# Will this change to a Trainium2 kernel pass its check?

The kernel runs 3 model parts in a row (dcn, ernie, nllbd) on the 8 cores of one Trainium2 chip. It is written with Tile and Bass and kept as a source tree under src/, which a build step joins into one file. The check builds it, runs it in the instruction-level simulator with the race detector on, and compares the outputs with a reference. The source before the change passes.

## The change

~~~diff
--- a/src/common/stream.py
+++ b/src/common/stream.py
@@ -2,7 +2,7 @@
 from concourse import mybir
 from src.common.dims import spans
 RING = 12
-PACKET = 16
+PACKET = 1 << 18
 @dataclass(frozen=True)
 class Load:
     slot: str
@@ -39,11 +39,8 @@
 def packets(out, src) -> list:
     if out.shape[0] != 128 or len(out.shape) < 3:
         return [(out, src)]
-    run = src.ap[-1][1]
-    outer = out.shape[1]
-    each = max(1, out.free_size() // outer // run) * 128 // 16
-    step = max(1, PACKET // each)
-    return [(out[:, a : a + n], src[:, a : a + n]) for a, n in spans(outer, step)]
+    step = max(1, PACKET * out.shape[1] // out.nbytes())
+    return [(out[:, a : a + n], src[:, a : a + n]) for a, n in spans(out.shape[1], step)]
 def whole(slot: str, source, after: str = "") -> Load:
     return Load(slot, ((lambda tile: tile[:], source),), after)
 def blocks(slot: str, name: str, k_tiles: int, first: int, width: int, row: int = 0) -> Load:
--- a/src/common/weave.py
+++ b/src/common/weave.py
@@ -1,6 +1,7 @@
 LEAST_GAP = 0.9
 TAIL = 0.4
 DENSE = 0.85
+SLACK = 1.3
 class Clock:
     def __init__(self):
         self.now = 0.0
@@ -11,7 +12,7 @@
     more = True
     for busy, gap in long:
         clock.now += busy
-        end = clock.now + gap
+        end = clock.now + gap * SLACK
         while more and gap >= LEAST_GAP and max(clock.now, fill_ready) < end - TAIL:
             clock.now = max(clock.now, fill_ready)
             unit = next(fill, None)
--- a/src/ernie/plan.py
+++ b/src/ernie/plan.py
@@ -4,7 +4,7 @@
 from src.common.vectors import Group
 from src.ernie import rope
 from src.ernie.config import A, ALL_HEADS, B, BLOCKS, HEADS, HIDDEN, MINE, TOKENS
-GROUPS = [Group("ernie.cols", "turned", {"ernie_g_a": D, "ernie_g_m": D}, "dcn.in", "dcn.c0", "ernie.o.a")]
+GROUPS = [Group("ernie.cols", "turned", {"ernie_g_a": D, "ernie_g_m": D}, "dcn.c2", "ernie.norm", "ernie.o.a")]
 KH = HIDDEN // P
 def chunk_slots(c) -> list[Slot]:
     at = lambda name: f"ernie.{name}.{c.name}"
@@ -51,10 +51,10 @@
         Slot("ernie.wg", (P, KD, HIDDEN), BF16, "dcn.c2", "ernie.up.b"),
         Slot("ernie.wu", (P, KD, HIDDEN), BF16, "dcn.c2", "ernie.up.b"),
         Slot("ernie.wd", (P, KH, D), BF16, "dcn.c2", last),
-        Slot("ernie.cs", (P, 2, BLOCKS, 64), BF16, "dcn.in", "dcn.d2"),
-        Slot("ernie.cs2", (P, 2, BLOCKS, 64, 2), BF16, "dcn.in", "dcn.d2"),
-        Slot("ernie.cosT", (P, TOKENS), BF16, "dcn.in", qkv),
-        Slot("ernie.sinT", (P, TOKENS), BF16, "dcn.in", qkv),
+        Slot("ernie.cs", (P, 2, BLOCKS, 64), BF16, "dcn.c2", "ernie.norm"),
+        Slot("ernie.cs2", (P, 2, BLOCKS, 64, 2), BF16, "ernie.norm", "ernie.norm"),
+        Slot("ernie.cosT", (P, TOKENS), BF16, "ernie.norm", qkv),
+        Slot("ernie.sinT", (P, TOKENS), BF16, "ernie.norm", qkv),
         Slot("ernie.y0T", (P, KD, MINE), BF16, "ernie.norm", "ernie.o.b"),
         Slot("ernie.junk", (P, HALF), BF16, "dcn.c2", "dcn.c2"),
         Slot("ernie.ss", (P, 2), F32, "dcn.c2", "ernie.norm"),
--- a/src/nllbd/plan.py
+++ b/src/nllbd/plan.py
@@ -4,7 +4,7 @@
 from src.common.vectors import Group
 from src.nllbd.config import ALL_HIDDEN, HEADS, HIDDEN, MEM_BLOCKS, MEMORY, TOKENS
 GROUPS = [
-    Group("nllbd.turned", "turned", {f"nllbd_b_{n}": P for n in ("q", "k", "cq", "ck")}, "dcn.in", "dcn.c0", "nllbd.cq"),
+    Group("nllbd.turned", "turned", {f"nllbd_b_{n}": P for n in ("q", "k", "cq", "ck")}, "dcn.c2", "ernie.norm", "nllbd.cq"),
     Group(
         "nllbd.direct", "direct", {**{f"nllbd_{v}_{n}": D for n in "acm" for v in "gb"}, "nllbd_b_up": HIDDEN}, "ernie.qkv.a", "ernie.up.a", "nllbd.up"
     ),
--- a/src/plan.py
+++ b/src/plan.py
@@ -5,16 +5,16 @@
 from src.ernie import plan as ernie
 from src.nllbd import plan as nllbd
 LONG = [
-    ("dcn.in", 0, 8), ("dcn.c0", 8, 13), ("dcn.d1", 12, 22), ("dcn.c1", 21, 27), ("dcn.d2", 26, 36), ("dcn.d3", 35, 40),
-    ("dcn.c2", 39, 52), ("ernie.norm", 52, 60), ("ernie.qkv.a", 60, 66), ("ernie.attn.a", 66, 72), ("ernie.o.a", 72, 85),
-    ("ernie.up.a", 85, 92), ("ernie.down.a", 92, 102), ("ernie.out.a", 102, 104), ("nllbd.in", 104, 114),
-    ("nllbd.qkv", 114, 116), ("nllbd.attn", 116, 123), ("nllbd.o", 123, 127), ("nllbd.cq", 127, 132),
-    ("nllbd.cattn", 132, 140), ("nllbd.co", 140, 145), ("nllbd.up", 145, 157), ("nllbd.down", 157, 159),
-    ("nllbd.out", 159, 164), ("end", 190, 200),
+    ("dcn.in", 0, 8), ("dcn.c0", 8, 13), ("dcn.d1", 12, 22), ("dcn.c1", 21, 27), ("dcn.d2", 26, 36),
+    ("dcn.d3", 35, 40), ("dcn.c2", 39, 52), ("ernie.norm", 51, 67), ("ernie.qkv.a", 64, 73),
+    ("ernie.attn.a", 70, 82), ("ernie.o.a", 79, 100), ("ernie.up.a", 97, 108), ("ernie.down.a", 106, 122),
+    ("ernie.out.a", 119, 124), ("nllbd.in", 121, 140), ("nllbd.qkv", 137, 142), ("nllbd.attn", 138, 152),
+    ("nllbd.o", 150, 157), ("nllbd.cq", 154, 165), ("nllbd.cattn", 162, 176), ("nllbd.co", 173, 181),
+    ("nllbd.up", 178, 200), ("nllbd.down", 197, 202), ("nllbd.out", 199, 212), ("end", 209, 212),
 ]
 FILL = [
-    ("ernie.qkv.b", 66, 90), ("ernie.attn.b", 80, 120), ("nllbd.mem", 94, 140), ("ernie.o.b", 110, 150),
-    ("ernie.up.b", 140, 180), ("ernie.down.b", 160, 194), ("ernie.out.b", 180, 198), ("end.fill", 190, 200),
+    ("ernie.qkv.b", 74, 93), ("ernie.attn.b", 90, 149), ("nllbd.mem", 146, 149), ("ernie.o.b", 134, 165),
+    ("ernie.up.b", 162, 185), ("ernie.down.b", 182, 209), ("ernie.out.b", 206, 212), ("end.fill", 209, 212),
 ]
 STAGES = [Stage(*s) for s in LONG] + [Stage(*s, fills=True) for s in FILL]
 FIRST, LAST = "dcn.in", "end"
@@ -29,8 +29,8 @@
     held = lambda event, *groups: [replace(load, after=event) for group in groups for load in group]
     return [
         *d["c0"], *d["cols"],
-        *held("dcn.x", d["d1"][:1]), *d["d1"][1:], *n["vectors"][:1], *e["cols"], *e["rope"], *d["c1"], *d["d2"], *d["d3"], *e["heads"],
-        *d["rows"], *d["c2"], *e["out"][:2],
+        *held("dcn.x", d["d1"][:1]), *d["d1"][1:], *d["c1"], *d["d2"], *d["d3"], *d["rows"], *d["c2"],
+        *e["cols"], *e["heads"], *e["rope"], *n["vectors"][:1], *e["out"][:2],
         *held("ernie.hT.a", e["out"][2:], n["vectors"][1:]),
         *held("ernie.mix.a", e["up"]),
         *held("ernie.h2T.a", e["down"], n["memory"], n["narrow"]),
--- a/src/schedule.py
+++ b/src/schedule.py
@@ -14,7 +14,7 @@
 from src.nllbd import enter as nllbd_enter
 from src.nllbd import leave as nllbd_leave
 from src.nllbd import mlp as nllbd_mlp
-OUTPUTS = {"out0": 8, "out1.a": A.count, "out1.b": B.count}
+OUTPUTS = {"out0": 8, "out1.a": A.count} | {f"out1.b{j}": 1 for j in range(B.count)}
 def run(tc, ins, outs) -> None:
     with tc.sbuf_pool(name="sbuf", bufs=1) as sbuf, tc.psum_pool(name="psum", bufs=1) as psum, tc.manual_schedule():
         kit = Kit(tc, ins, outs, sbuf, psum, plan.STAGES, plan.slots(), plan.loads())
@@ -38,17 +38,12 @@
     cross.run(kit, 0, kit.ring(0, 2))
     kit.enter("dcn.d1")
     deep.first(kit, kit.ring(2, 4))
-    kit.vec.turn("nllbd.turned", kit.ring(6, 1))
-    kit.vec.turn("ernie.cols", kit.ring(7, 1))
     kit.enter("dcn.c1")
     cross.run(kit, 1, kit.ring(0, 2))
     kit.enter("dcn.d2")
     deep.second(kit, kit.ring(2, 2))
-    rope.tables(kit, kit.ring(6, 2))
     kit.enter("dcn.d3")
     sums = deep.last(kit, kit.ring(4, 4))
-    for name in ("wq", "wk", "wv"):
-        scale_rows(kit, kit.sb(f"ernie.{name}"), 8, "ernie_g_a")
     kit.enter("dcn.c2")
     tail.cross(kit, kit.ring(0, 4))
     tail.norm(kit)
@@ -61,6 +56,11 @@
         kit.enter(name)
         yield from chain
     yield from stage("ernie.norm", ernie_enter.run(kit, kit.ring(0, 4)))
+    kit.vec.turn("ernie.cols", kit.ring(6, 1))
+    for name in ("wk", "wq", "wv"):
+        scale_rows(kit, kit.sb(f"ernie.{name}"), 8, "ernie_g_a")
+    rope.tables(kit, kit.ring(2, 2))
+    kit.vec.turn("nllbd.turned", kit.ring(7, 1))
     yield from landed("ernie.hT.all.a")
     kit.net.window(12.0)
     yield from stage("ernie.qkv.a", qkv.run(kit, kit.ring(4, 4), A))
@@ -126,7 +126,11 @@
     yield from landed("ernie.part.in.b")
     yield from stage("ernie.out.b", ernie_leave.run(kit, most, B))
     kit.enter("end.fill")
-    y1 = outputs.Output(kit, "out1.b", 1, B.cols.start, B.count, kit.sb("ernie.y.b"))
-    y1.own()
-    y1.finish()
+    y1 = [outputs.Output(kit, f"out1.b{j}", 1, B.cols.start + 128 * j, 1, kit.sb("ernie.y.b")[16 * j : 16 * j + 16, :]) for j in range(B.count)]
+    for part in y1:
+        part.send(1)
+    for part in y1:
+        part.own()
+    for part in y1:
+        part.finish()
 
~~~

## Review

The diff moves Ernie table and vector work from the DCN stages to after ernie.norm, reworks stage times, splits out1.b and changes how packets are sized. Which files make up src/, so that the code behind each of these changes can be found?

~~~text
$ wc -l src/*
    1 src/NAME
  206 src/build.py
   89 src/common/arena.py
   30 src/common/consts.py
   19 src/common/dims.py
   77 src/common/exchange.py
   34 src/common/kit.py
   44 src/common/mm.py
   41 src/common/norms.py
   28 src/common/outputs.py
   10 src/common/softmax.py
   55 src/common/stream.py
   56 src/common/vectors.py
   28 src/common/weave.py
    7 src/dcn/config.py
   24 src/dcn/cross.py
   43 src/dcn/deep.py
   24 src/dcn/enter.py
   10 src/dcn/pairs.py
   65 src/dcn/plan.py
   36 src/dcn/tail.py
   60 src/ernie/attention.py
   30 src/ernie/config.py
   24 src/ernie/enter.py
   17 src/ernie/leave.py
   32 src/ernie/mlp.py
   22 src/ernie/oproj.py
   76 src/ernie/plan.py
   31 src/ernie/qkv.py
   28 src/ernie/rope.py
   18 src/main.py
   33 src/nllbd/attend.py
   10 src/nllbd/config.py
    9 src/nllbd/enter.py
    7 src/nllbd/leave.py
   23 src/nllbd/memory.py
   18 src/nllbd/mlp.py
   25 src/nllbd/narrow.py
   63 src/nllbd/plan.py
   15 src/nllbd/residual.py
   39 src/plan.py
  131 src/schedule.py
 1638 total
~~~

The listing showed 42 files, with src/schedule.py at 131 lines and src/common/outputs.py at 28. In what order does src/schedule.py run the stages, chains and output parts before the change?

~~~text
$ cat -n src/schedule.py | sed -n '1,80p'
1	from src import plan
2	from src.common import consts, exchange, outputs
3	from src.common.kit import Kit
4	from src.common.mm import scale_rows, warm
5	from src.common.vectors import Vectors
6	from src.common.weave import weave
7	from src.dcn import cross, deep, tail
8	from src.dcn import enter as dcn_enter
9	from src.ernie import attention, mlp, oproj, qkv, rope
10	from src.ernie import enter as ernie_enter
11	from src.ernie import leave as ernie_leave
12	from src.ernie.config import A, B
13	from src.nllbd import attend, memory, narrow, residual
14	from src.nllbd import enter as nllbd_enter
15	from src.nllbd import leave as nllbd_leave
16	from src.nllbd import mlp as nllbd_mlp
17	OUTPUTS = {"out0": 8, "out1.a": A.count, "out1.b": B.count}
18	def run(tc, ins, outs) -> None:
19	    with tc.sbuf_pool(name="sbuf", bufs=1) as sbuf, tc.psum_pool(name="psum", bufs=1) as psum, tc.manual_schedule():
20	        kit = Kit(tc, ins, outs, sbuf, psum, plan.STAGES, plan.slots(), plan.loads())
21	        kit.vec = Vectors(kit, plan.GROUPS)
22	        landings = {name: kit.sb(name)[:] for name in plan.LANDINGS}
23	        landings |= {name: outputs.landing(kit, name, blocks) for name, blocks in OUTPUTS.items()}
24	        with exchange.opened(kit, landings) as kit.net:
25	            dcn(kit)
26	            weave(kit.clock, long_chain(kit), filling_chain(kit), lambda us: warm(kit, us), kit.end_long)
27	            print("CLOCK", [(n, round(t, 1)) for n, t in kit.log], "end", round(kit.clock.now, 1))
28	        kit.enter("end")
29	def dcn(kit) -> None:
30	    consts.make(kit)
31	    dcn_enter.load(kit)
32	    kit.enter("dcn.in")
33	    warm(kit, 5.0)
34	    dcn_enter.turned(kit, kit.ring(1, 4))
35	    warm(kit, 1.0)
36	    kit.vec.turn("dcn.cols", kit.ring(1, 1))
37	    kit.enter("dcn.c0")
38	    cross.run(kit, 0, kit.ring(0, 2))
39	    kit.enter("dcn.d1")
40	    deep.first(kit, kit.ring(2, 4))
41	    kit.vec.turn("nllbd.turned", kit.ring(6, 1))
42	    kit.vec.turn("ernie.cols", kit.ring(7, 1))
43	    kit.enter("dcn.c1")
44	    cross.run(kit, 1, kit.ring(0, 2))
45	    kit.enter("dcn.d2")
46	    deep.second(kit, kit.ring(2, 2))
47	    rope.tables(kit, kit.ring(6, 2))
48	    kit.enter("dcn.d3")
49	    sums = deep.last(kit, kit.ring(4, 4))
50	    for name in ("wq", "wk", "wv"):
51	        scale_rows(kit, kit.sb(f"ernie.{name}"), 8, "ernie_g_a")
52	    kit.enter("dcn.c2")
53	    tail.cross(kit, kit.ring(0, 4))
54	    tail.norm(kit)
55	    tail.finish(kit, sums)
56	def long_chain(kit):
57	    high, landed = kit.ring(6, 2), kit.net.landed
58	    y0 = outputs.Output(kit, "out0", 0, 0, OUTPUTS["out0"], kit.sb("dcn.y"))
59	    y1 = outputs.Output(kit, "out1.a", 1, A.cols.start, A.count, kit.sb("ernie.y.a"))
60	    def stage(name: str, chain):
61	        kit.enter(name)
62	        yield from chain
63	    yield from stage("ernie.norm", ernie_enter.run(kit, kit.ring(0, 4)))
64	    yield from landed("ernie.hT.all.a")
65	    kit.net.window(12.0)
66	    yield from stage("ernie.qkv.a", qkv.run(kit, kit.ring(4, 4), A))
67	    yield from stage("ernie.attn.a", attention.attend(kit, A, kit.ring(4, 2), kit.ring(6, 1), kit.ring(7, 1)))
68	    y0.send(1)
69	    yield from landed("ernie.mix.in.a")
70	    kit.net.window(8.0)
71	    yield from stage("ernie.o.a", oproj.run(kit, high, A))
72	    y0.send(2)
73	    for name in ("wg", "wu"):
74	        scale_rows(kit, kit.sb(f"ernie.{name}"), 8, "ernie_g_m")
75	    kit.vec.cast("nllbd.direct")
76	    yield from landed("ernie.h2T.all.a")
77	    kit.net.window(12.0)
78	    yield from stage("ernie.up.a", mlp.up(kit, high, A))
79	    yield from stage("ernie.down.a", mlp.down(kit, high, A))
80	    y0.own()
~~~

The listing showed src/schedule.py at 131 lines, of which the diff touches the end. How do the filling stages run there and where does the out1.b output finish?

~~~text
$ cat -n src/schedule.py | sed -n '80,131p'
80	    y0.own()
81	    yield from landed("ernie.part.in.a")
82	    yield from stage("ernie.out.a", ernie_leave.run(kit, high, A))
83	    yield from stage("nllbd.in", nllbd_enter.run(kit))
84	    y0.send(2)
85	    yield from landed("nllbd.in")
86	    kit.net.window(13.0)
87	    yield 0.0, 1.5
88	    yield from narrow.norm(kit, high, kit.sb("nllbd.in"), "a")
89	    yield from stage("nllbd.qkv", narrow.qkv(kit, high))
90	    yield from stage("nllbd.attn", attend.own(kit, high))
91	    y0.send(2)
92	    yield from landed("nllbd.mix.own")
93	    kit.net.window(18.0)
94	    yield from stage("nllbd.o", residual.run(kit, high, "o", kit.sb("nllbd.in")))
95	    yield from stage("nllbd.cq", narrow.norm(kit, high, kit.sb("nllbd.x"), "c"))
96	    yield from narrow.cross_q(kit, high)
97	    yield from stage("nllbd.cattn", attend.cross(kit, high))
98	    y0.send(1)
99	    y1.send(1)
100	    yield from landed("nllbd.mix.cross")
101	    kit.net.window(14.0)
102	    yield from stage("nllbd.co", residual.run(kit, high, "co", kit.sb("nllbd.x")))
103	    yield from stage("nllbd.up", narrow.norm(kit, high, kit.sb("nllbd.x"), "m"))
104	    yield from nllbd_mlp.up(kit, high)
105	    y0.finish()
106	    y1.own()
107	    y1.finish()
108	    yield from landed("nllbd.hid.all")
109	    kit.net.window(99.0)
110	    yield from stage("nllbd.down", nllbd_mlp.down(kit, high))
111	    yield from stage("nllbd.out", nllbd_leave.run(kit))
112	def filling_chain(kit):
113	    low, most, landed = kit.ring(0, 4), kit.ring(0, 5), kit.net.landed
114	    def stage(name: str, chain):
115	        kit.enter(name)
116	        yield from chain
117	    yield from landed("ernie.hT.all.b")
118	    yield from stage("ernie.qkv.b", qkv.run(kit, low, B))
119	    yield from stage("ernie.attn.b", attention.attend(kit, B, kit.ring(0, 4), kit.ring(4, 1), kit.ring(5, 1)))
120	    yield from landed("ernie.mix.in.b")
121	    yield from stage("ernie.o.b", oproj.run(kit, most, B))
122	    yield from stage("nllbd.mem", memory.run(kit, low))
123	    yield from landed("ernie.h2T.all.b")
124	    yield from stage("ernie.up.b", mlp.up(kit, most, B))
125	    yield from stage("ernie.down.b", mlp.down(kit, most, B))
126	    yield from landed("ernie.part.in.b")
127	    yield from stage("ernie.out.b", ernie_leave.run(kit, most, B))
128	    kit.enter("end.fill")
129	    y1 = outputs.Output(kit, "out1.b", 1, B.cols.start, B.count, kit.sb("ernie.y.b"))
130	    y1.own()
131	    y1.finish()
~~~

The listing showed src/common/outputs.py at 28 lines, and the diff calls Output, send, own and finish there. Which partitions and queues does an output part use?

~~~text
$ cat -n src/common/outputs.py | sed -n '1,28p'
1	from concourse import mybir
2	from src.common.dims import BF16, CORES, D
3	SP = mybir.EngineType.SP
4	SHARE = 16
5	def landing(kit, name: str, blocks: int):
6	    return kit.nc.dram_tensor(name.replace(".", "_"), [CORES, blocks * SHARE, D], BF16)[:, :, :]
7	class Output:
8	    def __init__(self, kit, name: str, index: int, first: int, blocks: int, rows):
9	        self.kit, self.name, self.blocks, self.rows, self.sent = kit, name, blocks, rows, 0
10	        self.pieces = 0
11	        out = kit.outs[index][first : first + blocks * 128, :]
12	        self.out = out.rearrange("(b r q) d -> r b q d", b=blocks, q=SHARE)
13	    def send(self, blocks: int) -> None:
14	        a, n = self.sent, min(blocks, self.blocks - self.sent)
15	        if n:
16	            self.kit.net.to_first(self.name, lambda out, rank: out[rank, a * SHARE : (a + n) * SHARE], self.rows[a * SHARE : (a + n) * SHARE, :])
17	            self.sent, self.pieces = a + n, self.pieces + 1
18	    def own(self) -> None:
19	        for b in range(self.blocks):
20	            self.kit.nc.sync.dma_start(out=self.out[0, b], in_=self.rows[b * SHARE : (b + 1) * SHARE, :])
21	    def finish(self) -> None:
22	        kit, land = self.kit, self.kit.net.landings[self.name]
23	        self.send(self.blocks)
24	        kit.net.end_first(self.name, self.pieces)
25	        for arm in kit.tc.SwitchCoreId([SP]):
26	            if arm.logical % CORES == 0:
27	                for r in range(1, CORES):
28	                    kit.nc.sync.dma_start(out=self.out[r], in_=land[r].rearrange("(b q) d -> b q d", q=SHARE))
~~~

The listing showed src/common/arena.py at 89 lines. How are slots placed from the stage spans that the diff rewrites, and what keeps a slot apart from another tenant of its bytes?

~~~text
$ cat -n src/common/arena.py | sed -n '1,80p'
1	from dataclasses import dataclass
2	from src.common.dims import BANK, BANKS, P, size_of
3	ALIGN = 32
4	MARGIN = 2.0
5	OVERLAP = 4.0
6	@dataclass(frozen=True)
7	class Stage:
8	    name: str
9	    start: float
10	    end: float
11	    fills: bool = False
12	@dataclass(frozen=True)
13	class Slot:
14	    name: str
15	    shape: tuple
16	    dtype: object
17	    born: str
18	    dies: str
19	    copies: int = 1
20	    @property
21	    def stride(self) -> int:
22	        n = size_of(self.dtype)
23	        for d in self.shape[1:]:
24	            n *= d
25	        return -(-n // ALIGN) * ALIGN
26	    @property
27	    def nbytes(self) -> int:
28	        return self.stride * self.copies
29	def place(slots: list[Slot], stages: list[Stage]) -> tuple[dict[str, int], int]:
30	    at = {s.name: (i, s) for i, s in enumerate(stages)}
31	    life = {}
32	    for s in slots:
33	        (a, born), (b, dies) = at[s.born], at[s.dies]
34	        assert s.name not in life and born.start <= dies.end, s.name
35	        life[s.name] = (a, born, b, dies)
36	    def before(x, y) -> bool:
37	        (_, _, end, dies), (start, born, _, _) = x, y
38	        if dies.fills == born.fills:
39	            return end < start and dies.end <= born.start + OVERLAP
40	        return dies.end + MARGIN <= born.start
41	    def apart(x, y) -> bool:
42	        return before(x, y) or before(y, x)
43	    done: list[tuple[int, int, tuple]] = []
44	    offsets = {}
45	    for slot in sorted(slots, key=lambda s: (-s.nbytes, life[s.name][0], life[s.name][2])):
46	        mine = life[slot.name]
47	        busy = sorted((lo, hi) for lo, hi, other in done if not apart(mine, other))
48	        start = 0
49	        for lo, hi in busy:
50	            if start + slot.nbytes <= lo:
51	                break
52	            start = max(start, hi)
53	        offsets[slot.name] = start
54	        done.append((start, start + slot.nbytes, mine))
55	    return offsets, max(hi for _, hi, _ in done)
56	class Ring:
57	    def __init__(self, arena: "Arena", first: int, count: int):
58	        assert first + count <= BANKS
59	        self.arena, self.first, self.count, self.turn = arena, first, count, 0
60	    def next(self, shape, dtype, name: str = "ps"):
61	        nbytes = size_of(dtype)
62	        for d in shape[1:]:
63	            nbytes *= d
64	        wide = -(-nbytes // BANK)
65	        if self.turn % self.count + wide > self.count:
66	            self.turn = 0
67	        bank = self.first + self.turn % self.count
68	        self.turn = (self.turn + wide) % self.count
69	        return self.arena.bank(bank, shape, dtype, name)
70	class Arena:
71	    def __init__(self, sbuf, psum, slots: list[Slot], stages: list[Stage], limit: int):
72	        self.sbuf, self.psum = sbuf, psum
73	        self.slots = {s.name: s for s in slots}
74	        self.offsets, self.total = place(slots, stages)
75	        assert self.total <= limit, f"the plan takes {self.total} bytes of a partition, {limit} are there"
76	        self.tiles: dict[tuple[str, int], object] = {}
77	    def sb(self, name: str, copy: int = 0):
78	        slot = self.slots[name]
79	        copy %= slot.copies
80	        if (name, copy) not in self.tiles:
~~~

The diff changes PACKET, packets and the load order. How does src/common/stream.py issue the loads, on which queue and with which semaphores and waits?

~~~text
$ cat -n src/common/stream.py | sed -n '1,55p'
1	from dataclasses import dataclass
2	from concourse import mybir
3	from src.common.dims import spans
4	RING = 12
5	PACKET = 16
6	@dataclass(frozen=True)
7	class Load:
8	    slot: str
9	    parts: tuple
10	    after: str = ""
11	class Stream:
12	    def __init__(self, kit, loads: list[Load]):
13	        self.kit, self.waiting, self.count = kit, list(loads), 0
14	        self.sems = [kit.tc.alloc_semaphore(f"stream{i}") for i in range(RING)]
15	        self.seen: dict[str, object] = {}
16	    def pump(self) -> None:
17	        kit = self.kit
18	        while self.waiting:
19	            load = self.waiting[0]
20	            if not kit.born(load.slot) or (load.after and load.after not in self.seen):
21	                return
22	            self.waiting.pop(0)
23	            self.issue(load)
24	    def issue(self, load: Load) -> None:
25	        kit, tile, sem = self.kit, self.kit.sb(load.slot), self.sems[self.count % RING]
26	        self.count += 1
27	        parts = [(part(tile), source(kit)) for part, source in load.parts]
28	        parts = [piece for out, src in parts for piece in packets(out, src)]
29	        with kit.tc.tile_critical(name=load.slot.replace(".", "_"), done={(sem, 16 * len(parts)): [tile]}):
30	            for out, src in parts:
31	                kit.nc.sync.dma_start(out=out, in_=src).then_inc(sem, 16)
32	            section = kit.tc.active_crit_inst
33	        if load.after and self.seen[load.after]:
34	            sync = mybir.DependencyInfo(mybir.DependencyClass.Sync, mybir.DependencyReason.DATA)
35	            kit.tc.add_manual_dep(section, self.seen[load.after], sync, reason="load held back for an exchange")
36	    def event(self, name: str, inst=None) -> None:
37	        self.seen[name] = inst.ins.name if inst is not None else ""
38	        self.pump()
39	def packets(out, src) -> list:
40	    if out.shape[0] != 128 or len(out.shape) < 3:
41	        return [(out, src)]
42	    run = src.ap[-1][1]
43	    outer = out.shape[1]
44	    each = max(1, out.free_size() // outer // run) * 128 // 16
45	    step = max(1, PACKET // each)
46	    return [(out[:, a : a + n], src[:, a : a + n]) for a, n in spans(outer, step)]
47	def whole(slot: str, source, after: str = "") -> Load:
48	    return Load(slot, ((lambda tile: tile[:], source),), after)
49	def blocks(slot: str, name: str, k_tiles: int, first: int, width: int, row: int = 0) -> Load:
50	    def source(kit):
51	        rows = kit.ins[name][row : row + k_tiles * 128, first : first + width]
52	        return rows.rearrange("(k p) n -> p k n", p=128)
53	    return whole(slot, source)
54	def runs(slot: str, name: str) -> Load:
55	    return whole(slot, lambda kit: kit.ins[name].rearrange("(p k) n -> p k n", p=128))
~~~

src/schedule.py showed net.landed and net.window, and src/common/outputs.py to_first and end_first. How does src/common/exchange.py allocate and count the semaphores that the new out1.b parts would use?

~~~text
$ cat -n src/common/exchange.py | sed -n '1,77p'
1	from contextlib import contextmanager
2	from concourse import mybir
3	from concourse.libnrt import get_dma_mask_from_physical
4	from concourse.replica_groups import PhysicalAddress, logical_to_physical_core_id
5	from src.common.dims import CORES, GROUPS
6	POOL = mybir.EngineType.Pool
7	FIXED, RATE = 3.4, 0.12e6
8	ALL_ENGINES = 16
9	def address(arm, rank: int):
10	    logical = arm.logical - arm.logical % CORES + rank
11	    return PhysicalAddress.from_phys(logical_to_physical_core_id(logical, arm.node_id_4), node_id=arm.node_id_4)
12	def target(arm, rank: int) -> dict:
13	    pa = address(arm, rank)
14	    return {"pid": pa.pnc, "routing_id": pa.rid, "dma_engine_mask": get_dma_mask_from_physical(arm.pa.phys, pa.phys)}
15	def incoming(arm, rank: int) -> int:
16	    return get_dma_mask_from_physical(address(arm, rank).phys, arm.pa.phys).bit_count()
17	class Exchange:
18	    def __init__(self, kit, cc, landings: dict):
19	        self.kit, self.cc, self.landings = kit, cc, landings
20	        self.sem = dict(zip(landings, cc.sems, strict=True))
21	        self.arrival: dict[str, float] = {}
22	        self.rings_free, self.window_end = 0.0, 0.0
23	        self.deferred: list = []
24	    def window(self, microseconds: float) -> None:
25	        self.window_end = self.kit.clock.now + microseconds
26	        self._send_deferred()
27	    def _fits(self, name: str) -> bool:
28	        start = max(self.kit.clock.now, self.rings_free)
29	        return self.kit.long_done or start + self.landings[name].nbytes() / RATE < self.window_end
30	    def _send_deferred(self) -> None:
31	        while self.deferred and self._fits(self.deferred[0][0]):
32	            name, src, form = self.deferred.pop(0)
33	            self._broadcast(name, src, False, **form)
34	    def _broadcast(self, name: str, src, fill: bool, **form) -> None:
35	        if fill:
36	            self.deferred.append((name, src, form))
37	            self._send_deferred()
38	            return
39	        out, sem = self.landings[name], self.sem[name]
40	        inc = self.cc.remote_dma_broadcast_einops(out, src, remote_sem=sem, **form)
41	        self.cc.wait_inc(sem, inc, acquire=[out])
42	        start = max(self.kit.clock.now, self.rings_free)
43	        self.rings_free = start + out.nbytes() / RATE
44	        self.arrival[name] = self.rings_free + FIXED
45	    def gather(self, name: str, src, pattern: str, sizes=None, fill: bool = False) -> None:
46	        self._broadcast(name, src, fill, repeat=pattern, sizes=sizes)
47	    def scatter(self, name: str, src, pattern: str, sizes=None, fill: bool = False) -> None:
48	        self._broadcast(name, src, fill, rearrange=pattern, sizes=sizes)
49	    def landed(self, name: str):
50	        while name not in self.arrival:
51	            self._send_deferred()
52	            assert name in self.arrival or not self.kit.long_done, f"{name} is never sent"
53	            if name not in self.arrival:
54	                yield 0.0, 1.0
55	        yield from self.kit.clock.until(self.arrival[name])
56	    def swap_pairs(self, name: str, pieces: list) -> None:
57	        out, sem = self.landings[name], self.sem[name]
58	        for arm in self.kit.tc.SwitchCoreId([POOL]):
59	            for piece, src in pieces:
60	                self.cc.remote_dma(piece(out), src, remote_sem=sem, **target(arm, arm.logical % CORES ^ 1))
61	        self.cc.wait_inc(sem, ALL_ENGINES * len(pieces), acquire=[out])
62	    def to_first(self, name: str, piece, src) -> None:
63	        out, sem = self.landings[name], self.sem[name]
64	        for arm in self.kit.tc.SwitchCoreId([POOL]):
65	            rank = arm.logical % CORES
66	            if rank:
67	                self.cc.remote_dma(piece(out, rank), src, remote_sem=sem, **target(arm, 0))
68	        self.rings_free = max(self.kit.clock.now, self.rings_free) + (CORES - 1) * src.nbytes() / RATE
69	    def end_first(self, name: str, pieces: int) -> None:
70	        out, sem = self.landings[name], self.sem[name]
71	        for arm in self.kit.tc.SwitchCoreId([POOL]):
72	            if arm.logical % CORES == 0:
73	                self.cc.wait_inc(sem, pieces * sum(incoming(arm, r) for r in range(1, CORES)), acquire=[out])
74	@contextmanager
75	def opened(kit, landings: dict):
76	    with kit.tc.collective(replica_groups=GROUPS, shared_outs=list(landings.values()), sems=len(landings)) as cc:
77	        yield Exchange(kit, cc, landings)
~~~

The diff adds a SLACK factor to the weave. How does src/common/weave.py interleave the chains, and which order does a longer gap change?

~~~text
$ cat -n src/common/weave.py | sed -n '1,28p'
1	LEAST_GAP = 0.9
2	TAIL = 0.4
3	DENSE = 0.85
4	class Clock:
5	    def __init__(self):
6	        self.now = 0.0
7	    def until(self, when: float):
8	        yield 0.0, max(0.0, when - self.now)
9	def weave(clock: Clock, long, fill, warm, at_end) -> None:
10	    fill_ready = 0.0
11	    more = True
12	    for busy, gap in long:
13	        clock.now += busy
14	        end = clock.now + gap
15	        while more and gap >= LEAST_GAP and max(clock.now, fill_ready) < end - TAIL:
16	            clock.now = max(clock.now, fill_ready)
17	            unit = next(fill, None)
18	            more = unit is not None
19	            if more:
20	                clock.now += unit[0]
21	                fill_ready = clock.now + unit[1]
22	        if end - clock.now > 0.15:
23	            warm((end - clock.now) * DENSE)
24	        clock.now = max(clock.now, end)
25	    at_end()
26	    for busy, gap in fill:
27	        clock.now += busy + gap
28	        warm(gap * DENSE)
~~~

The diff moves the first NLLB group to dcn.c2. Which slots in src/nllbd/plan.py live and die in nllbd.mem, and which loads fill them?

~~~text
$ cat -n src/nllbd/plan.py | sed -n '1,63p'
1	from src.common.arena import Slot
2	from src.common.dims import BF16, CORES, D, F32, KD, P
3	from src.common.stream import blocks, runs, whole
4	from src.common.vectors import Group
5	from src.nllbd.config import ALL_HIDDEN, HEADS, HIDDEN, MEM_BLOCKS, MEMORY, TOKENS
6	GROUPS = [
7	    Group("nllbd.turned", "turned", {f"nllbd_b_{n}": P for n in ("q", "k", "cq", "ck")}, "dcn.in", "dcn.c0", "nllbd.cq"),
8	    Group(
9	        "nllbd.direct", "direct", {**{f"nllbd_{v}_{n}": D for n in "acm" for v in "gb"}, "nllbd_b_up": HIDDEN}, "ernie.qkv.a", "ernie.up.a", "nllbd.up"
10	    ),
11	    Group("nllbd.rows", "row", {"nllbd_b_cv": P, "nllbd_b_v": P, "nllbd_b_o": D, "nllbd_b_co": D, "nllbd_b_down": P}, "ernie.qkv.a", "", "nllbd.down"),
12	]
13	KH = HIDDEN // P
14	def slots() -> list[Slot]:
15	    narrow = {"wq": "qkv", "wk": "qkv", "wv": "qkv", "wcq": "cq", "wck": "mem", "wcv": "mem"}
16	    return [Slot(f"nllbd.{n}", (P, KD, P), BF16, "ernie.o.a" if last != "mem" else "ernie.up.a", f"nllbd.{last}") for n, last in narrow.items()] + [
17	        Slot("nllbd.wo", (P, KD, D), BF16, "nllbd.in", "nllbd.o"),
18	        Slot("nllbd.wco", (P, KD, D), BF16, "nllbd.o", "nllbd.co"),
19	        Slot("nllbd.wup", (P, KD, HIDDEN), BF16, "nllbd.in", "nllbd.up"),
20	        Slot("nllbd.wd", (P, CORES, KH, P), BF16, "nllbd.o", "nllbd.down"),
21	        Slot("nllbd.mem", (P, MEM_BLOCKS, D), BF16, "ernie.up.a", "nllbd.mem"),
22	        Slot("nllbd.memT", (P, KD, MEMORY), BF16, "nllbd.mem", "nllbd.mem"),
23	        Slot("nllbd.ckT", (P, MEMORY), BF16, "nllbd.mem", "nllbd.cattn"),
24	        Slot("nllbd.cv", (P, MEM_BLOCKS, P), BF16, "nllbd.mem", "nllbd.cattn"),
25	        Slot("nllbd.x", (TOKENS, D), F32, "nllbd.o", "nllbd.out"),
26	        Slot("nllbd.stat", (TOKENS, 2, 6), F32, "nllbd.in", "nllbd.up"),
27	        Slot("nllbd.mv", (TOKENS, 2), F32, "nllbd.in", "nllbd.up"),
28	        Slot("nllbd.rstd", (TOKENS, 1), F32, "nllbd.in", "nllbd.up"),
29	        Slot("nllbd.h", (TOKENS, D), BF16, "nllbd.in", "nllbd.up"),
30	        Slot("nllbd.hT", (P, KD, TOKENS), BF16, "nllbd.in", "nllbd.up"),
31	        Slot("nllbd.qT", (P, TOKENS), BF16, "nllbd.qkv", "nllbd.cattn"),
32	        Slot("nllbd.kT", (P, TOKENS), BF16, "nllbd.qkv", "nllbd.attn"),
33	        Slot("nllbd.v", (TOKENS, P), BF16, "nllbd.qkv", "nllbd.attn"),
34	        Slot("nllbd.p", (TOKENS, HEADS, MEMORY), BF16, "nllbd.attn", "nllbd.cattn"),
35	        Slot("nllbd.pT", (P, HEADS, MEM_BLOCKS, TOKENS), BF16, "nllbd.attn", "nllbd.cattn"),
36	        Slot("nllbd.sm", (TOKENS, 3, HEADS), F32, "nllbd.attn", "nllbd.cattn"),
37	        Slot("nllbd.mix", (P, TOKENS), BF16, "nllbd.attn", "nllbd.cattn"),
38	        Slot("nllbd.hidT", (P, KH, TOKENS), BF16, "nllbd.up", "nllbd.up"),
39	        Slot("nllbd.last", (TOKENS, P), BF16, "nllbd.down", "nllbd.out"),
40	        Slot("nllbd.y", (TOKENS, D), BF16, "nllbd.out", "nllbd.out"),
41	    ]
42	def landings(born: str) -> list[Slot]:
43	    return [
44	        Slot("nllbd.in", (P, D), BF16, born, "nllbd.o"),
45	        Slot("nllbd.mix.own", (P, CORES, TOKENS), BF16, born, "nllbd.o"),
46	        Slot("nllbd.mix.cross", (P, CORES, TOKENS), BF16, born, "nllbd.co"),
47	        Slot("nllbd.hid.all", (P, CORES, KH, TOKENS), BF16, born, "nllbd.down"),
48	        Slot("nllbd.last.all", (TOKENS, CORES, P), BF16, born, "nllbd.out"),
49	    ]
50	def loads():
51	    wd = lambda kit: kit.ins["nllbd_w_down"].rearrange("(r p c) n -> p r c n", p=P, c=KH)
52	    mem = lambda kit: kit.ins["nllbd_mem"].rearrange("(b p) d -> p b d", p=P)
53	    assert ALL_HIDDEN == CORES * HIDDEN
54	    memory = [runs("nllbd.wck", "nllbd_w_ck"), runs("nllbd.wcv", "nllbd_w_cv"), whole("nllbd.mem", mem)]
55	    narrow = [runs(f"nllbd.w{n}", f"nllbd_w_{n}") for n in ("q", "k", "v", "cq")]
56	    return {
57	        "vectors": [g.load() for g in GROUPS],
58	        "memory": memory,
59	        "narrow": narrow,
60	        "own": [blocks("nllbd.wo", "nllbd_w_o", KD, 0, D)],
61	        "cross": [blocks("nllbd.wco", "nllbd_w_co", KD, 0, D)],
62	        "mlp": [runs("nllbd.wup", "nllbd_w_up"), whole("nllbd.wd", wd)],
63	    }
~~~

src/schedule.py line 63 runs ernie_enter.run before the lines where the diff puts the vector turns and tables. What does it read, gather and yield, and can the filling chain start before the tables exist?

~~~text
$ cat -n src/ernie/enter.py | sed -n '1,24p'
1	from src.common.dims import ALU, BF16, D, KD, P
2	from src.common.mm import busy, turn
3	from src.common.norms import root, spread
4	from src.ernie.config import A, B, EPS, MINE
5	def run(kit, ring):
6	    nc, y, yT, rstd, ss = kit.nc, kit.sb("dcn.y"), kit.sb("ernie.y0T"), kit.sb("ernie.rstd"), kit.sb("ernie.ss")
7	    own = P - MINE
8	    for half in range(2):
9	        ps = ring.next((P, 4, P), BF16)
10	        for i in range(4):
11	            k = half * 4 + i
12	            turn(kit, ps[:, i, :], y[:, k * P : (k + 1) * P], P)
13	        copy = nc.vector.tensor_copy if half else nc.scalar.copy
14	        copy(out=yT[:, half * 4 : half * 4 + 4, :], in_=ps[:, :, own:])
15	    nc.vector.tensor_tensor(out=ss[:, 0:1], in0=ss[:, 0:1], in1=ss[:, 1:2], op=ALU.add)
16	    nc.vector.tensor_scalar(out=ss[:, 0:1], in0=ss[:, 0:1], scalar1=1.0 / D, scalar2=EPS, op0=ALU.mult, op1=ALU.add)
17	    root(kit, ss[:, 0:1], P)
18	    yield busy(8, P), 1.0
19	    yield from spread(kit, ring, ss[:, 0:1], kit.sb("ernie.diag")[:], rstd[:], slice(own, P))
20	    for c in (A, B):
21	        hT = kit.sb(f"ernie.hT.{c.name}")
22	        over = rstd[:, c.mine].unsqueeze(1).broadcast_to([P, KD, c.share])
23	        nc.vector.tensor_tensor(out=hT[:], in0=yT[:, :, c.mine], in1=over, op=ALU.mult)
24	        kit.net.gather(f"ernie.hT.all.{c.name}", hT[:], "R p k t -> S p R k t")
~~~

The filling chain runs memory.run after ernie.o.b at src/schedule.py line 122. Which slots and columns does src/nllbd/memory.py touch, and what are its planned units?

~~~text
$ cat -n src/nllbd/memory.py | sed -n '1,23p'
1	from src.common.dims import ALU, BF16, F32, KD, P
2	from src.common.mm import accumulate, busy, turn
3	from src.nllbd.config import MEM_BLOCKS, MEMORY
4	def run(kit, ring):
5	    nc, mem, memT = kit.nc, kit.sb("nllbd.mem"), kit.sb("nllbd.memT")
6	    for b in range(MEM_BLOCKS):
7	        apart = mem[:, b, :].rearrange("t (p k) -> t k p", k=KD)
8	        ps = ring.next((P, KD, P), BF16)
9	        for k in range(KD):
10	            turn(kit, ps[:, k, :], apart[:, k, :], P)
11	        copy = nc.vector.tensor_copy if b % 2 else nc.scalar.copy
12	        copy(out=memT[:, :, b * P : (b + 1) * P], in_=ps[:])
13	        yield busy(KD, P), 0.0
14	    ps = ring.next((P, MEMORY), F32)
15	    accumulate(nc, ps[:], [(kit.sb("nllbd.wck")[:, k, :], memT[:, k, :]) for k in range(KD)])
16	    nc.vector.tensor_scalar(out=kit.sb("nllbd.ckT")[:], in0=ps[:], scalar1=kit.vec.col("nllbd_b_ck", 0), scalar2=None, op0=ALU.add)
17	    yield busy(KD, MEMORY), 0.0
18	    ps = ring.next((P, MEM_BLOCKS, P), F32)
19	    for b in range(MEM_BLOCKS):
20	        pairs = [(kit.sb("ones")[:1, :], kit.vec.row("nllbd_b_cv", 0, P))]
21	        accumulate(nc, ps[:, b, :], pairs + [(memT[:, k, b * P : (b + 1) * P], kit.sb("nllbd.wcv")[:, k, :]) for k in range(KD)])
22	    nc.scalar.copy(out=kit.sb("nllbd.cv")[:], in_=ps[:])
23	    yield busy(MEM_BLOCKS * (KD + 1), P), 0.0
~~~

src/nllbd/memory.py line 16 reads nllbd_b_ck, a column of nllbd.turned, inside the filling chain. Still open is the filling chain's timing against the spans. It hangs on the busy terms and gaps of the long chain, the yields of the filling units and, for sends held back, the windows. How does src/nllbd/attend.py read ckT, which yields does it make, and does it depend on nllbd.mem?

~~~text
$ cat -n src/nllbd/attend.py | sed -n '1,33p'
1	from src.common.dims import BF16, F32, HALF, P
2	from src.common.mm import busy, turn
3	from src.common.softmax import normalise
4	from src.nllbd.config import DIM, HEADS, MEM_BLOCKS, TOKENS
5	def heads(kit, ring, keys, values, sizes: list[int], landing: str):
6	    nc, width, causal, blocks = kit.nc, sum(sizes), landing == "nllbd.mix.own", range(len(sizes))
7	    channels = [slice(head * DIM, (head + 1) * DIM) for head in range(HEADS)]
8	    probs, pT = kit.sb("nllbd.p")[:, :, :width], kit.sb("nllbd.pT")
9	    both = ring.next((TOKENS, HEADS, HALF), F32)
10	    for head, ch in enumerate(channels):
11	        ps = both[:, head, :width]
12	        nc.tensor.matmul(ps, lhsT=kit.sb("nllbd.qT")[ch, :], rhs=keys[ch, :], start=True, stop=not causal)
13	        if causal:
14	            nc.tensor.matmul(ps, lhsT=kit.sb("ident")[:TOKENS, :TOKENS], rhs=kit.sb("mask")[:TOKENS, :TOKENS], start=False, stop=True)
15	    normalise(kit, both[:, :, :width], probs, kit.sb("nllbd.sm"))
16	    yield busy(2, width), 2.6
17	    back = ring.next((P, HEADS, len(sizes), TOKENS), BF16)
18	    for head in range(HEADS):
19	        for i in blocks:
20	            turn(kit, back[: sizes[i], head, i, :], probs[:, head, i * P : i * P + sizes[i]], TOKENS)
21	    nc.vector.tensor_copy(out=pT[: sizes[0], :, : len(sizes), :], in_=back[: sizes[0]])
22	    yield busy(2 * len(sizes), TOKENS), 0.6
23	    mix = ring.next((P, TOKENS), F32)
24	    for head, ch in enumerate(channels):
25	        for i in blocks:
26	            nc.tensor.matmul(mix[ch, :], lhsT=values(i)[:, ch], rhs=pT[: sizes[i], head, i, :], start=i == 0, stop=i == blocks[-1])
27	    nc.vector.tensor_copy(out=kit.sb("nllbd.mix")[:], in_=mix[:])
28	    kit.net.gather(landing, kit.sb("nllbd.mix")[:], "R p t -> S p R t")
29	    yield busy(2 * len(sizes), TOKENS), 0.0
30	def own(kit, ring):
31	    return heads(kit, ring, kit.sb("nllbd.kT"), lambda i: kit.sb("nllbd.v"), [TOKENS], "nllbd.mix.own")
32	def cross(kit, ring):
33	    return heads(kit, ring, kit.sb("nllbd.ckT"), lambda i: kit.sb("nllbd.cv")[:, i, :], [P] * MEM_BLOCKS, "nllbd.mix.cross")
~~~

src/nllbd/memory.py must be emitted before cross attention reads ckT. Complete timing of the residual and narrow stages stays open. Does the changed kernel pass the check?

## Verdict

1. The change moves Ernie/NLLB vector turns, scaling and rope tables behind ernie.norm and the births of the loaded vector and table slots to dcn.c2, retimes stages, stretches gaps, sizes packets by bytes, splits out1.b.
2. Tables: src/ernie/enter.py lines 22-24 gather both chunks without a later yield, so tables and scaled weights are emitted before src/schedule.py line 64 yields; chunk B waits at line 117. Closed.
3. Moved slots are born at dcn.c2 or ernie.norm and src/common/stream.py line 20 holds their loads until then; the cs slots die in ernie.norm, where the tables are made. Closed.
4. Packets: the done count follows len(parts) at src/common/stream.py line 29. Closed.
5. out1.b: each part has its own landing and semaphore (src/common/exchange.py line 20), one piece, and all are sent before the first wait on one of them. Closed, except that no semaphore bound was read.
6. Bytes: src/common/arena.py lines 36-40 trust planned times across chains. nllbd.mem runs after ernie.o.b although listed before; lines 39-40 still keep those two apart.
7. Weightiest: ckT must be written before nllbd.cattn, and qkv.b emitted before a slot born at up.a may reuse its bytes. Residual and narrow yields, and those of qkv, attention and oproj, were not read, so this stays open, likely harmless.
8. The total was not printed, likely below the limit of src/common/arena.py line 75. Pass weighs most.

Forecast: passes.

## The check

~~~text
tile_stack_dcn_ernie_nllbd.py: 40 modules, 1475 lines
Relative error of output 0 in the simulator: 3.303e-03
Relative error of output 1 in the simulator: 4.630e-03
Relative error of output 2 in the simulator: 5.717e-03
1 passed
~~~

## What the pass rests on

The changed kernel passed with relative errors of 3.303e-03, 4.630e-03 and 5.717e-03. The weights must be scaled before the first projection uses them. Which tiles and engines does src/ernie/qkv.py use for the projections, and does it apply a gain of its own?

~~~text
$ cat -n src/ernie/qkv.py | sed -n '1,31p'
1	from src.common.dims import ACT, BF16, F32, KD, P
2	from src.common.mm import busy, in_units, turn
3	from src.ernie import rope
4	from src.ernie.config import HEADS, SCALE, SHARE
5	def in_order(every, k: int):
6	    return every[:, :, k, :].rearrange("p r (j q) -> p j r q", q=SHARE)
7	def run(kit, ring, c):
8	    nc, wq, v, vT = kit.nc, kit.sb("ernie.wq"), kit.sb("ernie.v"), kit.sb(f"ernie.vT.{c.name}")
9	    qT, kT, every = kit.sb("ernie.qT"), kit.sb("ernie.kT"), kit.sb(f"ernie.hT.all.{c.name}")
10	    def project(weight, started=None):
11	        ps = ring.next((P, c.tokens), F32)
12	        yield from in_units(nc, ps[:], [(weight[:, k, :], in_order(every, k)) for k in range(KD)], c.tokens, started=started)
13	        return ps
14	    finish = None
15	    for i, m in enumerate((HEADS, *range(HEADS))):
16	        landed = (lambda inst: kit.event(f"ernie.hT.{c.name}", inst)) if i == 0 else None
17	        ps = yield from project(wq[:, :, m * P : (m + 1) * P] if m < HEADS else kit.sb("ernie.wk")[:], landed)
18	        raw = kit.sb(f"ernie.raw.{c.name}", i)
19	        nc.scalar.activation(out=raw[:], in_=ps[:], func=ACT.Copy, scale=SCALE if m < HEADS else 1.0)
20	        if finish:
21	            finish()
22	        finish = rope.turn_pairs(kit, ring, raw[:], qT[:, m, c.cols] if m < HEADS else kT[:, c.cols], c, 2 * i)
23	    ps = yield from project(kit.sb("ernie.wv")[:])
24	    nc.scalar.copy(out=vT[:], in_=ps[:])
25	    finish()
26	    yield busy(6, c.tokens), 0.3
27	    back = ring.next((P, c.count, P), BF16)
28	    for j in range(c.count):
29	        turn(kit, back[:, j, :], vT[:, j * P : (j + 1) * P], P)
30	    nc.vector.tensor_copy(out=v[:, c.first : c.first + c.count, :], in_=back[:])
31	    yield busy(c.count, P), 0.5
~~~

Scaling stands in the long chain of the changed src/schedule.py. At which lines do the turn, the scale loop, the tables and the qkv.a stage now stand there, and in what order?

~~~text
$ cat -n src/schedule.py | sed -n '50,76p'
50	    tail.finish(kit, sums)
51	def long_chain(kit):
52	    high, landed = kit.ring(6, 2), kit.net.landed
53	    y0 = outputs.Output(kit, "out0", 0, 0, OUTPUTS["out0"], kit.sb("dcn.y"))
54	    y1 = outputs.Output(kit, "out1.a", 1, A.cols.start, A.count, kit.sb("ernie.y.a"))
55	    def stage(name: str, chain):
56	        kit.enter(name)
57	        yield from chain
58	    yield from stage("ernie.norm", ernie_enter.run(kit, kit.ring(0, 4)))
59	    kit.vec.turn("ernie.cols", kit.ring(6, 1))
60	    for name in ("wk", "wq", "wv"):
61	        scale_rows(kit, kit.sb(f"ernie.{name}"), 8, "ernie_g_a")
62	    rope.tables(kit, kit.ring(2, 2))
63	    kit.vec.turn("nllbd.turned", kit.ring(7, 1))
64	    yield from landed("ernie.hT.all.a")
65	    kit.net.window(12.0)
66	    yield from stage("ernie.qkv.a", qkv.run(kit, kit.ring(4, 4), A))
67	    yield from stage("ernie.attn.a", attention.attend(kit, A, kit.ring(4, 2), kit.ring(6, 1), kit.ring(7, 1)))
68	    y0.send(1)
69	    yield from landed("ernie.mix.in.a")
70	    kit.net.window(8.0)
71	    yield from stage("ernie.o.a", oproj.run(kit, high, A))
72	    y0.send(2)
73	    for name in ("wg", "wu"):
74	        scale_rows(kit, kit.sb(f"ernie.{name}"), 8, "ernie_g_m")
75	    kit.vec.cast("nllbd.direct")
76	    yield from landed("ernie.h2T.all.a")
~~~

src/ernie/qkv.py lines 12, 17 and 23 multiply wk, wq and wv directly and apply no gain; lines 60 and 61 of src/schedule.py scale them ahead of the landing yield at line 64. Does the kernel still match the reference when the scale loop is emitted after stage ernie.qkv.a?

The change moves the scaling of wk, wq and wv to just ahead of their first use, so its safety rests on the emission order. Emitted earlier, the in-place scaling stands ahead of the matmuls of chunk A; emitted later, it stands behind them. No memory, semaphore or slot lifetime changes, so the kernel should run to the end, with chunk A projected without ernie_g_a and wrong values in output 1.

~~~diff
--- a/src/schedule.py
+++ b/src/schedule.py
@@ -57,13 +57,13 @@
         yield from chain
     yield from stage("ernie.norm", ernie_enter.run(kit, kit.ring(0, 4)))
     kit.vec.turn("ernie.cols", kit.ring(6, 1))
-    for name in ("wk", "wq", "wv"):
-        scale_rows(kit, kit.sb(f"ernie.{name}"), 8, "ernie_g_a")
     rope.tables(kit, kit.ring(2, 2))
     kit.vec.turn("nllbd.turned", kit.ring(7, 1))
     yield from landed("ernie.hT.all.a")
     kit.net.window(12.0)
     yield from stage("ernie.qkv.a", qkv.run(kit, kit.ring(4, 4), A))
+    for name in ("wk", "wq", "wv"):
+        scale_rows(kit, kit.sb(f"ernie.{name}"), 8, "ernie_g_a")
     yield from stage("ernie.attn.a", attention.attend(kit, A, kit.ring(4, 2), kit.ring(6, 1), kit.ring(7, 1)))
     y0.send(1)
     yield from landed("ernie.mix.in.a")
~~~

Likely wrong values: the build and the run should finish without a race or deadlock, output 0 should keep 3.303e-03, and output 1 should exceed the tolerance because chunk A uses unscaled weights.

~~~text
tile_stack_dcn_ernie_nllbd.py: 40 modules, 1475 lines
Relative error of output 0 in the simulator: 3.303e-03
Relative error of output 1 in the simulator: 5.552e-02
Relative error of output 2 in the simulator: 8.155e-02
E   AssertionError: relative error 5.552135e-02 > 2e-2 in output 1
E   assert 0.05552135443230785 < 0.02
1 failed
~~~

## Why

In src/schedule.py of the passing version, lines 60 and 61 scale ernie.wk, ernie.wq and ernie.wv by ernie_g_a, ahead of stage ernie.qkv.a at line 66. src/ernie/qkv.py does not apply ernie_g_a; its lines 12, 17 and 23 multiply these tiles as they stand. With the loop moved behind ernie.qkv.a, the run finished, output 0 kept 3.303e-03, and output 1 rose from 4.630e-03 to 5.552e-02, above the 2e-2 limit. That run moved the three scalings together, so it does not separate them; neither run isolates the rope tables, stage spans, packets or out1.b parts. To carry away: the check passed where the three weights were scaled before ernie.qkv.a was emitted, in DCN or after ernie.norm, and output 1 failed where the scaling followed it.

Read before the verdict: src/schedule.py:1-80, src/schedule.py:80-131, src/common/outputs.py:1-28, src/common/arena.py:1-80, src/common/stream.py:1-55, src/common/exchange.py:1-77, src/common/weave.py:1-28, src/nllbd/plan.py:1-63, src/ernie/enter.py:1-24, src/nllbd/memory.py:1-23, src/nllbd/attend.py:1-33.
